# Will this change to a Trainium2 kernel pass its check?

The kernel runs 3 model parts in a row (whispe, codegen350, persimmon) on the 8 cores of one Trainium2 chip. It is written with Tile and Bass and kept as a source tree under src/, which a build step joins into one file. The check builds it, runs it in the instruction-level simulator with the race detector on, and compares the outputs with a reference. The source before the change passes.

## The change

~~~diff
--- a/src/codegen350/hand_over.py
+++ b/src/codegen350/hand_over.py
@@ -2,7 +2,7 @@
 from src.common.landing import partial
 from src.common.params import row
 def load(k):
-    row(k, "c.bdn", k.ins["codegen350_b_down"])
+    row(k, "c.bdn", k.ins["codegen350_b_down"], k.nc.sync)
 def total(k, rows, tiles, bank):
     k.live[f"c.total{rows.start}"] = ps = k.banks.f32("c_sum", bank, 2)
     reduce_rows(k, ps[rows], [(j, partial(k, "e.got", 1024 * j, 1024)) for j in tiles], rows, "c.bdn", (k["w.y"],))
--- a/src/codegen350/norm_in.py
+++ b/src/codegen350/norm_in.py
@@ -4,8 +4,8 @@
 from src.common.params import columns
 from src.common.transpose import BLOCKS, turn_rows
 def load(k):
-    columns(k, "c.ga", k.ins["codegen350_g_a"], BLOCKS)
-    columns(k, "c.ba", k.ins["codegen350_b_a"], BLOCKS)
+    columns(k, "c.ga", k.ins["codegen350_g_a"], BLOCKS, k.nc.scalar)
+    columns(k, "c.ba", k.ins["codegen350_b_a"], BLOCKS, k.nc.scalar)
 def norm(k):
     normalize(k, k.take("c.z"), k["w.total0"], MINE)
 def send(k, bank):
--- a/src/codegen350/rotary.py
+++ b/src/codegen350/rotary.py
@@ -3,7 +3,7 @@
 def load(k):
     angle = k.take("c.angle")
     for i, x in enumerate(("cos", "sin")):
-        k.nc.gpsimd.dma_start(out=angle[:, i], in_=k.ins[f"codegen350_{x}"].rearrange("(j p) n -> p j n", p=PARTS))
+        k.nc.sync.dma_start(out=angle[:, i], in_=k.ins[f"codegen350_{x}"].rearrange("(j p) n -> p j n", p=PARTS))
 def tables(k):
     nc, angle, wide = k.nc, k["c.angle"], k.take("c.wide")
     for i, x in enumerate(("cos", "sin")):
--- a/src/common/consts.py
+++ b/src/common/consts.py
@@ -1,41 +1,39 @@
-import numpy as np
-from src.common.types import ALU, F32, PARTS, SLICE
+from src.common.types import ALU, AXIS, F32, PARTS, SLICE
 EPS = 1e-5
 NEG = -float(2**100)
+HEAD, TURNED = 64, 32
 class Consts:
     def __init__(self, kit):
         nc, self.kit = kit.nc, kit
-        self.ident = self._table("k.ident", np.eye(PARTS))
+        self.ident = kit.take("k.ident")
+        nc.gpsimd.memset(self.ident[:], 1.0)
+        self._where(self.ident, ALU.is_equal, -1, 1, 0.0)
         self.ones = kit.take("k.ones")
         nc.vector.memset(self.ones[:], 1.0)
         kit.take("k.rows")
         self.eps = kit.small.tile([PARTS, 1], F32, name="eps", bufs=1)
         nc.vector.memset(self.eps[:], EPS)
+    def _where(self, tile, op, step, per_partition, fill):
+        self.kit.nc.gpsimd.affine_select(
+            out=tile[:], in_=tile[:], pattern=[[step, PARTS]], compare_op=op, fill=fill, base=0, channel_multiplier=per_partition
+        )
     def late(self):
-        self.select = self._table("k.select", _select())
-        self.swap = self._table("k.swap", _swap())
-        hidden = {"k.mask_q": np.triu(np.ones((PARTS, PARTS)), 1), "k.mask_k": np.tril(np.ones((PARTS, PARTS)), -1)}
-        masks = [self._table(name, values) for name, values in hidden.items()]
-        for mask in masks:
-            self.kit.nc.gpsimd.tensor_scalar(out=mask[:], in0=mask[:], scalar1=NEG, scalar2=None, op0=ALU.mult)
-    def _table(self, name, values):
-        k = self.kit
-        t = k.take(name)
-        flat = np.ascontiguousarray(values, dtype=np.float32).reshape(PARTS, -1)
-        src = k.nc.inline_tensor(flat, name=name.replace(".", "_") + "_f32")
-        dst = t[:] if len(t.shape) == 2 else t[:].rearrange("p a b -> p (a b)")
-        k.nc.gpsimd.dma_start(out=dst, in_=src[:, :])
-        return t
-def _select(tiles=6):
-    s = np.zeros((PARTS, tiles, tiles * SLICE))
-    for p in range(PARTS):
-        for j in range(tiles):
-            s[p, j, j * SLICE + p % SLICE] = 1
-    return s
-def _swap(head=64, turned=32):
-    s = np.zeros((PARTS, PARTS))
-    for base in range(0, PARTS, head):
-        for even in range(base, base + turned, 2):
-            s[even + 1, even], s[even, even + 1] = -1, 1
-    return s
+        nc, k = self.kit.nc, self.kit
+        for name, sign in (("k.mask_q", 1), ("k.mask_k", -1)):
+            nc.gpsimd.memset(k.take(name)[:], 0.0)
+            self._where(k[name], ALU.is_ge, -sign, sign, NEG)
+        self.swap = k.take("k.swap")
+        nc.gpsimd.memset(self.swap[:], 0.0)
+        for base in range(0, PARTS, HEAD):
+            even, odd = (slice(base + i, base + TURNED + i, 2) for i in range(2))
+            nc.gpsimd.tensor_scalar(out=self.swap[:, even], in0=self.ident[:, odd], scalar1=-1.0, scalar2=None, op0=ALU.mult)
+            nc.gpsimd.tensor_copy(out=self.swap[:, odd], in_=self.ident[:, even])
+    def selectors(self):
+        nc, k = self.kit.nc, self.kit
+        self.select = k.take("k.select")
+        nc.vector.memset(self.select[:], 0.0)
+        by_row = self.ident[:].rearrange("p (r t) -> p t r", t=SLICE)
+        for j in range(self.select.shape[1]):
+            out = self.select[:, j, SLICE * j : SLICE * (j + 1)]
+            nc.vector.tensor_reduce(out=out, in_=by_row, axis=AXIS.X, op=ALU.max)
 
--- a/src/common/params.py
+++ b/src/common/params.py
@@ -1,20 +1,21 @@
-from src.common.types import F32, PARTS
+from src.common.types import BF16, F32, PARTS
 ROWS = {
     "p.bdn": (0, 0), "w.bo": (32, 0), "w.bdn": (32, 1024), "c.bdn": (64, 0), "w.bv": (64, 1024),
 }
 ROWS_SHAPE = (65, 2048)
-def columns(k, name, source, n):
-    return _load(k, name, source.rearrange("(p n) -> p n", n=n), n)
+def columns(k, name, source, n, queue=None):
+    _load(k, name, source.rearrange("(p n) -> p n", n=n), [PARTS, n], queue)
 def tall_columns(k, name, source, n):
-    return _load(k, name, source.rearrange("(n p) -> p n", p=PARTS), n)
-def _load(k, name, view, n):
-    out = k.live[name] = k.small.tile([PARTS, n], F32, name=name.replace(".", "_"), bufs=1)
+    _load(k, name, source.rearrange("(n p) -> p n", p=PARTS), [PARTS, n])
+def _load(k, name, view, shape, queue=None):
+    dtype = BF16 if queue else F32
+    out = k.live[name] = k.small.tile(shape, dtype, name=name.replace(".", "_"), bufs=1)
     with k.nc.allow_non_contiguous_dma(reason="small vector"):
-        k.nc.gpsimd.dma_start(out=out[:], in_=view)
-def row(k, name, source):
+        (queue or k.nc.gpsimd).dma_start(out=out[:], in_=view)
+def row(k, name, source, queue):
     p, at = ROWS[name]
     n = source.shape[0]
-    k.nc.gpsimd.dma_start(out=k["k.rows"][p : p + 1, at : at + n], in_=source.rearrange("(o n) -> o n", o=1))
+    queue.dma_start(out=k["k.rows"][p : p + 1, at : at + n], in_=source.rearrange("(o n) -> o n", o=1))
 def add_row(k, out, name, cols, **flags):
     p, at = ROWS[name]
     one = slice(p, p + 1)
--- a/src/persimmon/finish.py
+++ b/src/persimmon/finish.py
@@ -3,7 +3,7 @@
 from src.common.params import row
 from src.persimmon.config import FIRST, FIRST_COLUMN, ROWS, TILES
 def load(k):
-    row(k, "p.bdn", k.ins["persimmon_b_down"])
+    row(k, "p.bdn", k.ins["persimmon_b_down"], k.nc.sync)
 def run(k):
     y, box = k.take("p.y"), k["e.rows2"]
     for half in range(2):
--- a/src/persimmon/norm_in.py
+++ b/src/persimmon/norm_in.py
@@ -1,12 +1,12 @@
 from src.common.landing import hidden
 from src.common.norms import normalize
 from src.common.transpose import BLOCKS, turn_rows
-from src.common.types import F32, PARTS
+from src.common.types import BF16, PARTS
 from src.persimmon.config import ROWS
 def load(k):
     for x in ("g", "b"):
-        t = k.live[f"p.{x}m"] = k.small.tile([PARTS, 2, BLOCKS], F32, name=f"p_{x}m", bufs=1)
-        k.nc.gpsimd.dma_start(out=t[:], in_=k.ins[f"persimmon_{x}_m"].rearrange("(h p k) -> p h k", h=2, k=BLOCKS))
+        t = k.live[f"p.{x}m"] = k.small.tile([PARTS, 2, BLOCKS], BF16, name=f"p_{x}m", bufs=1)
+        k.nc.sync.dma_start(out=t[:], in_=k.ins[f"persimmon_{x}_m"].rearrange("(h p k) -> p h k", h=2, k=BLOCKS))
 def norm(k):
     normalize(k, k.take("p.z"), k[f"c.total{ROWS.start}"], ROWS)
 def send(k, bank):
--- a/src/schedule.py
+++ b/src/schedule.py
@@ -37,19 +37,22 @@
     return [*tables, *landing.BUFFERS, *weights, *w_plan.WORK, *c_plan.WORK, *p_plan.WORK]
 def load(k):
     w_norm.load(k)
-    w_qkv.load(k)
+    for one in (w_qkv.load, w_out.load, w_hand.load, c_norm.load):
+        one(k)
+    k.nc.scalar.preload_act_table_set(EXP_SET)
     k.stream.run(w_plan.LOADS + c_plan.LOADS)
+    for one in (w_up.load, c_up.load, p_up.load):
+        one(k)
+    w_attend.prepare(k)
     k.local_rows(k.take_rows("w.xl", w.MINE), k.ins["whispe_x"], w.TILES)
-    w_attend.prepare(k)
-    for one in (w_out.load, w_up.load, w_hand.load, c_rotary.load, c_norm.load, c_up.load, c_hand.load):
-        one(k)
-    for one in (p_norm.load, p_up.load, p_finish.load):
+    for one in (c_rotary.load, c_hand.load, p_norm.load, p_finish.load):
         one(k)
     k.consts.late()
 def run(k):
     w_norm.run(k, w_qkv.Projections(k).step)
     k.stream.run(p_plan.UP_LOADS)
     w_attend.run(k, lambda: k.stream.run(p_plan.DOWN_LOADS))
+    k.consts.selectors()
     w_out.prepare(k)
     w_out.project(k, w.LEAD, 2)
     warm(k, 7, 10)
--- a/src/whispe/hand_over.py
+++ b/src/whispe/hand_over.py
@@ -2,7 +2,7 @@
 from src.common.landing import partial
 from src.common.params import row
 def load(k):
-    row(k, "w.bdn", k.ins["whispe_b_down"])
+    row(k, "w.bdn", k.ins["whispe_b_down"], k.nc.scalar)
 def total(k, rows, tiles, bank):
     k.live[f"w.total{rows.start}"] = ps = k.banks.f32("w_sum", bank, 2)
     parts = [(j, partial(k, "e.got", 1024 * j, 1024)) for j in tiles]
--- a/src/whispe/norm_in.py
+++ b/src/whispe/norm_in.py
@@ -1,4 +1,4 @@
-from src.common.norms import EXP_SET, gain_bias, inverse_deviation, moments_act, moments_dve, shift_scale
+from src.common.norms import gain_bias, inverse_deviation, moments_act, moments_dve, shift_scale
 from src.common.params import columns
 from src.common.transpose import BLOCKS, turn, warm
 from src.common.types import F32, PARTS
@@ -12,7 +12,6 @@
         (k.nc.sync, k.nc.scalar)[i % 2].dma_start(out=x[:, i, :], in_=src[:, i, :])
     columns(k, "w.ga", k.ins["whispe_g_a"], BLOCKS)
     columns(k, "w.ba", k.ins["whispe_b_a"], BLOCKS)
-    k.nc.scalar.preload_act_table_set(EXP_SET)
 def measure(k, half):
     x = k["w.x"]
     tiles = [x[:, i, :] for i in range(3 * half, 3 * half + 3)]
--- a/src/whispe/out_proj.py
+++ b/src/whispe/out_proj.py
@@ -5,9 +5,9 @@
 from src.common.types import ALU
 from src.whispe.config import MINE
 def load(k):
-    row(k, "w.bo", k.ins["whispe_b_o"])
-    columns(k, "w.gm", k.ins["whispe_g_m"], BLOCKS)
-    columns(k, "w.bm", k.ins["whispe_b_m"], BLOCKS)
+    row(k, "w.bo", k.ins["whispe_b_o"], k.nc.scalar)
+    columns(k, "w.gm", k.ins["whispe_g_m"], BLOCKS, k.nc.scalar)
+    columns(k, "w.bm", k.ins["whispe_b_m"], BLOCKS, k.nc.scalar)
 def prepare(k):
     k.take("w.z")
     for name in ("w.hi", "w.lo"):
--- a/src/whispe/qkv.py
+++ b/src/whispe/qkv.py
@@ -4,7 +4,7 @@
 def load(k):
     tall_columns(k, "w.bq", k.ins["whispe_b_q"], 1)
     tall_columns(k, "w.bk", k.ins["whispe_b_k"], 1)
-    row(k, "w.bv", k.ins["whispe_b_v"])
+    row(k, "w.bv", k.ins["whispe_b_v"], k.nc.scalar)
 class Projections:
     def __init__(self, k):
         self.k, self.ps = k, {}
~~~

## Review

The diff reorders the load phase in src/schedule.py, moves small loads from the gpsimd queue to sync and scalar, and turns consts tables into computed ones with selectors called late. What does src/schedule.py run after load, and which steps come after w_attend.run?

~~~text
$ cat -n src/schedule.py | sed -n '1,80p'
1	from src.codegen350 import attend as c_attend
2	from src.codegen350 import config as c
3	from src.codegen350 import down as c_down
4	from src.codegen350 import ffn_up as c_up
5	from src.codegen350 import hand_over as c_hand
6	from src.codegen350 import norm_in as c_norm
7	from src.codegen350 import plan as c_plan
8	from src.codegen350 import qkv as c_qkv
9	from src.codegen350 import rotary as c_rotary
10	from src.common import landing
11	from src.common.norms import EXP_SET
12	from src.common.transpose import warm
13	from src.persimmon import down as p_down
14	from src.persimmon import ffn_up as p_up
15	from src.persimmon import finish as p_finish
16	from src.persimmon import norm_in as p_norm
17	from src.persimmon import plan as p_plan
18	from src.whispe import attend as w_attend
19	from src.whispe import config as w
20	from src.whispe import ffn_down as w_down
21	from src.whispe import ffn_up as w_up
22	from src.whispe import hand_over as w_hand
23	from src.whispe import norm_in as w_norm
24	from src.whispe import out_proj as w_out
25	from src.whispe import plan as w_plan
26	from src.whispe import qkv as w_qkv
27	STAGES = (
28	    "start", "w.norm", "w.qkv", "w.values", "w.attend", "w.out", "w.up", "w.down", "w.hand", "c.norm", "w.late", "c.qkv", "w.last",
29	    "c.attend", "c.up", "c.down", "c.hand", "p.norm", "c.late", "p.up", "p.down", "p.finish", "end",
30	)
31	LEAD, TRAIL = range(4), range(4, 6)
32	C_LEAD, C_TRAIL = range(2, 4), range(2)
33	def shards():
34	    return {**w_plan.SHARDS, **c_plan.SHARDS, **p_plan.SHARDS}
35	def buffers(tables):
36	    weights = [*w_plan.WEIGHTS, *c_plan.WEIGHTS, *p_plan.WEIGHTS]
37	    return [*tables, *landing.BUFFERS, *weights, *w_plan.WORK, *c_plan.WORK, *p_plan.WORK]
38	def load(k):
39	    w_norm.load(k)
40	    w_qkv.load(k)
41	    k.stream.run(w_plan.LOADS + c_plan.LOADS)
42	    k.local_rows(k.take_rows("w.xl", w.MINE), k.ins["whispe_x"], w.TILES)
43	    w_attend.prepare(k)
44	    for one in (w_out.load, w_up.load, w_hand.load, c_rotary.load, c_norm.load, c_up.load, c_hand.load):
45	        one(k)
46	    for one in (p_norm.load, p_up.load, p_finish.load):
47	        one(k)
48	    k.consts.late()
49	def run(k):
50	    w_norm.run(k, w_qkv.Projections(k).step)
51	    k.stream.run(p_plan.UP_LOADS)
52	    w_attend.run(k, lambda: k.stream.run(p_plan.DOWN_LOADS))
53	    w_out.prepare(k)
54	    w_out.project(k, w.LEAD, 2)
55	    warm(k, 7, 10)
56	    w_out.norm(k, w.LEAD)
57	    w_out.send(k, w.LEAD, 4, "e.h0", "w.hl0")
58	    w_out.project(k, w.TRAIL, 0)
59	    warm(k, 7, 10)
60	    w_out.norm(k, w.TRAIL)
61	    w_out.send(k, w.TRAIL, 4, "e.h1", "w.hl1")
62	    c_rotary.tables(k)
63	    w_up.run(k, w.LEAD, "e.h0", 4, 2)
64	    w_down.run(k, LEAD, (0, 2, 4, 6), lambda j: j != 0 and w_down.send(k, 0 if j == 1 else j, j + 1))
65	    w_up.run(k, w.TRAIL, "e.h1", 0, 4, later=True)()
66	    k.nc.scalar.preload_act_table_set(EXP_SET)
67	    k.take_rows("w.y", w.MINE)
68	    w_hand.total(k, w.LEAD, LEAD, 2)
69	    c_norm.norm(k)
70	    w_down.run(k, TRAIL, (4, 6), lambda j: None)
71	    c_norm.send(k, 0)
72	    w_down.send(k, 4, 6)
73	    w_hand.store(k, w.LEAD)
74	    c_attend.prepare(k)
75	    k.take_rows("c.y", c.MINE.stop)
76	    warm(k, 7, 16)
77	    c_qkv.project(k, 4)
78	    store_lead = c_up.run(k, c.LEAD, 0)
79	    c_qkv.values(k, 7)
80	    w_hand.total(k, w.TRAIL, TRAIL, 2)
~~~

Schedule lines 49 to 62 put w_norm.run, UP_LOADS, w_attend.run before w_out.prepare, and the new selectors call falls between; c_rotary.tables follows at line 62. Hazards named: dtype of k.rows and c.angle on queues that cannot cast, k.select bytes shared with another live tile, and readers of select before selectors. Where are these tables defined, placed and read in src/?

~~~text
$ grep -rnE 'k\.(rows|select|swap|ident|mask_q|mask_k|ones)\b|c\.(angle|wide)|consts\.|ROWS_SHAPE|\.(select|swap|ident)\b' src
src/main.py:9:from src.common.params import ROWS_SHAPE
src/main.py:14:    Buffer("k.ident", (128, 128), BF16, "start", "end"),
src/main.py:15:    Buffer("k.select", (128, 6, 96), BF16, "start", "end"),
src/main.py:16:    Buffer("k.swap", (128, 128), BF16, "start", "end"),
src/main.py:17:    Buffer("k.mask_q", (128, 128), BF16, "start", "end"),
src/main.py:18:    Buffer("k.mask_k", (128, 128), BF16, "start", "end"),
src/main.py:19:    Buffer("k.ones", (128, 512), BF16, "start", "end"),
src/main.py:20:    Buffer("k.rows", ROWS_SHAPE, BF16, "start", "end"),
src/schedule.py:48:    k.consts.late()
src/common/params.py:5:ROWS_SHAPE = (65, 2048)
src/common/params.py:17:    k.nc.gpsimd.dma_start(out=k["k.rows"][p : p + 1, at : at + n], in_=source.rearrange("(o n) -> o n", o=1))
src/common/params.py:21:    rhs = k["k.rows"][one, at + cols.start : at + cols.stop]
src/common/params.py:22:    k.nc.tensor.matmul(out, lhsT=k.consts.ones[one, : out.shape[0]], rhs=rhs, **flags)
src/common/transpose.py:4:    k.nc.tensor.matmul(out, lhsT=src, rhs=k.consts.ident[rows, rows], start=True, stop=True)
src/common/transpose.py:18:        k.nc.tensor.matmul(ps[:, 0, :], lhsT=k.consts.ones[:, :128], rhs=k.consts.ones[:], start=True, stop=True)
src/common/consts.py:8:        self.ident = self._table("k.ident", np.eye(PARTS))
src/common/consts.py:9:        self.ones = kit.take("k.ones")
src/common/consts.py:11:        kit.take("k.rows")
src/common/consts.py:15:        self.select = self._table("k.select", _select())
src/common/consts.py:16:        self.swap = self._table("k.swap", _swap())
src/common/consts.py:17:        hidden = {"k.mask_q": np.triu(np.ones((PARTS, PARTS)), 1), "k.mask_k": np.tril(np.ones((PARTS, PARTS)), -1)}
src/common/finish.py:6:    nc, sel = k.nc, k.consts.select
src/common/finish.py:11:            nc.tensor.matmul(ps[:, n, :], lhsT=k.consts.ident[:, rows], rhs=one[:, wide], start=False, stop=False)
src/common/attention.py:30:            nc.tensor.matmul(ps[:, 0, tile], lhsT=k.consts.ident[:], rhs=k["k.mask_q"][:], start=False, stop=True)
src/common/attention.py:40:                k.nc.tensor.matmul(out, lhsT=self.nmax[c][:, h, i : i + 1], rhs=k.consts.ident[:], start=True, stop=True)
src/common/attention.py:53:                nc.tensor.matmul(at[:, :PARTS], lhsT=k.consts.ident[:], rhs=k["k.mask_k"][:], start=False, stop=True)
src/common/norms.py:26:    k.nc.scalar.activation(out=rstd[rows, :], in_=mv[rows, :, 1], func=ACT.Ln, bias=k.consts.eps[rows, :])
src/whispe/out_proj.py:21:        nc.tensor.matmul(out, lhsT=k.consts.ident[:, rows], rhs=k["w.xl"][:, cols], start=False, stop=False)
src/codegen350/plan.py:20:    Buffer("c.angle", (128, 2, 4, 16), BF16, "start", "w.out"),
src/codegen350/plan.py:21:    Buffer("c.wide", (128, 2, 4, 128), BF16, "w.out", "w.out"),
src/codegen350/rotary.py:4:    angle = k.take("c.angle")
src/codegen350/rotary.py:8:    nc, angle, wide = k.nc, k["c.angle"], k.take("c.wide")
src/codegen350/rotary.py:18:            nc.tensor.transpose(ps[:, j, :], wide[:, i, j, :], k.consts.ident[:])
src/codegen350/rotary.py:23:    nc.tensor.matmul(ps[:, 0, :], lhsT=k.consts.swap[:], rhs=raw, start=True, stop=True)
src/codegen350/qkv.py:25:        nc.tensor.transpose(vt[:, j, :], k["c.raw"][:, 2, PARTS * j : PARTS * (j + 1)], k.consts.ident[:])
~~~

The tables are bfloat16 buffers living start to end in src/main.py lines 14 to 20; select is read in src/common/finish.py line 6, masks in src/common/attention.py, swap in src/codegen350/rotary.py line 23. Open: whether the changed bfloat16 parameter tiles fit their readers. Where are the gain and bias tiles read?

~~~text
$ grep -rnE '\b[wcp]\.(ga|ba|gm|bm|bq|bk|xl|bup|bu)\b|\.small\b|def (take|take_rows|local_rows|gain_bias|shift_scale|turn|turn_rows|run|prepare|load)\b|p\.\{x\}m' src
src/schedule.py:38:def load(k):
src/schedule.py:42:    k.local_rows(k.take_rows("w.xl", w.MINE), k.ins["whispe_x"], w.TILES)
src/schedule.py:49:def run(k):
src/common/params.py:11:    out = k.live[name] = k.small.tile([PARTS, n], F32, name=name.replace(".", "_"), bufs=1)
src/common/transpose.py:2:def turn(k, out, z, rows, block):
src/common/transpose.py:5:def turn_rows(k, name, bank, out, z, rows, send=None):
src/common/kit.py:15:    def take(self, name):
src/common/kit.py:18:    def take_rows(self, name, used):
src/common/kit.py:24:    def local_rows(self, tile, source, tiles):
src/common/arena.py:40:    def take(self, name):
src/common/stream.py:12:    def run(self, loads):
src/common/consts.py:12:        self.eps = kit.small.tile([PARTS, 1], F32, name="eps", bufs=1)
src/common/attention.py:22:            self.nmax[c] = k.small.tile([PARTS, 2, 2], BF16, name=f"{self.tag}_nmax{c}", bufs=1)
src/common/attention.py:65:        rec = k.small.tile([PARTS, CHUNK], F32, name=f"{self.tag}_rec")
src/common/attention.py:79:    def prepare(self):
src/common/norms.py:5:    mv = k.small.tile([PARTS, len(xs), 2], F32, name="ln_mv")
src/common/norms.py:11:    stats = k.small.tile([PARTS, n, 6], F32, name="ln_stats")
src/common/norms.py:17:    sums = k.small.tile([PARTS, 3], F32, name="ln_sums")
src/common/norms.py:25:    rstd = k.small.tile([PARTS, mv.shape[1]], F32, name="ln_rstd")
src/common/norms.py:29:def shift_scale(k, z, x, mv, rstd, i, rows):
src/common/norms.py:37:    shift = k.small.tile([PARTS, 1], F32, name="ln_shift")
src/common/norms.py:45:def gain_bias(k, out, turned, gain, bias, engine):
src/whispe/ffn_down.py:3:def run(k, tiles, banks, then):
src/whispe/ffn_up.py:6:def load(k):
src/whispe/ffn_up.py:7:    tall_columns(k, "w.bup", k.ins["whispe_b_up"], HIDDEN // 128)
src/whispe/ffn_up.py:8:def run(k, rows, landing, bank, group, later=False):
src/whispe/ffn_up.py:13:        k.nc.scalar.activation(out=out, in_=pre, func=ACT.Gelu_apprx_tanh, bias=k["w.bup"][:, m : m + 1])
src/whispe/ffn_up.py:16:        k, "w_up", h, k["w.wup"], positions, bank, group, emit, lambda kb: scale_block(k, h, kb, k["w.gm"], k["w.bm"]), later
src/whispe/norm_in.py:8:def load(k):
src/whispe/norm_in.py:13:    columns(k, "w.ga", k.ins["whispe_g_a"], BLOCKS)
src/whispe/norm_in.py:14:    columns(k, "w.ba", k.ins["whispe_b_a"], BLOCKS)
src/whispe/norm_in.py:19:    mv = k.small.tile([PARTS, 3, 2], F32, name=f"w_mv{half}", bufs=1)
src/whispe/norm_in.py:32:    gain_bias(k, h[:, fb, cols], ps[:, 0, :HALF], k["w.ga"][:, fb : fb + 1], k["w.ba"][:, fb : fb + 1], engine)
src/whispe/norm_in.py:40:def run(k, then):
src/whispe/hand_over.py:4:def load(k):
src/whispe/plan.py:19:    Buffer("w.xl", (128, 1024), BF16, "start", "w.out"),
src/whispe/out_proj.py:7:def load(k):
src/whispe/out_proj.py:9:    columns(k, "w.gm", k.ins["whispe_g_m"], BLOCKS)
src/whispe/out_proj.py:10:    columns(k, "w.bm", k.ins["whispe_b_m"], BLOCKS)
src/whispe/out_proj.py:11:def prepare(k):
(72 lines in all)
~~~

Gain and bias are read in src/common/norms.py line 45 gain_bias (whispe norm_in line 32) and in scale_block, called at src/whispe/ffn_up.py line 16 for w.gm and w.bm, which the change makes bfloat16; the listing shows 40 of its 72 lines. Which engine instruction uses these columns in norms.py, and with what operand role?

~~~text
$ cat -n src/common/norms.py | sed -n '1,70p'
1	from src.common.types import ACT, ALU, F32, PARTS
2	EXP_SET = "natural_log_exp_and_others"
3	CHUNK = 512
4	def moments(k, xs, rows):
5	    mv = k.small.tile([PARTS, len(xs), 2], F32, name="ln_mv")
6	    for i, x in enumerate(xs):
7	        moments_dve(k, x, mv[rows, i, :], rows)
8	    return mv
9	def moments_dve(k, x, mv, rows):
10	    nc, n = k.nc, x.shape[-1] // CHUNK
11	    stats = k.small.tile([PARTS, n, 6], F32, name="ln_stats")
12	    for c in range(n):
13	        nc.vector.bn_stats(out=stats[rows, c, :], in_=x[rows, c * CHUNK : (c + 1) * CHUNK])
14	    nc.vector.bn_aggr(out=mv, in_=stats[rows, :, :])
15	def moments_act(k, x, mv, junk):
16	    nc, inv = k.nc, 1.0 / x.shape[-1]
17	    sums = k.small.tile([PARTS, 3], F32, name="ln_sums")
18	    total, minus, squares = (sums[:, i : i + 1] for i in range(3))
19	    nc.scalar.activation(out=junk, in_=x, func=ACT.Identity, accum_out=total)
20	    nc.scalar.activation(out=minus, in_=total, func=ACT.Identity, scale=-inv)
21	    nc.scalar.activation(out=junk, in_=x, func=ACT.Square, bias=minus, accum_out=squares)
22	    nc.scalar.activation(out=mv[:, 0:1], in_=total, func=ACT.Identity, scale=inv)
23	    nc.scalar.activation(out=mv[:, 1:2], in_=squares, func=ACT.Identity, scale=inv)
24	def inverse_deviation(k, mv, rows):
25	    rstd = k.small.tile([PARTS, mv.shape[1]], F32, name="ln_rstd")
26	    k.nc.scalar.activation(out=rstd[rows, :], in_=mv[rows, :, 1], func=ACT.Ln, bias=k.consts.eps[rows, :])
27	    k.nc.scalar.activation(out=rstd[rows, :], in_=rstd[rows, :], func=ACT.Exp, scale=-0.5)
28	    return rstd
29	def shift_scale(k, z, x, mv, rstd, i, rows):
30	    k.nc.vector.tensor_scalar(
31	        out=z[rows, :], in0=x[rows, :], scalar1=mv[rows, i, 0:1], scalar2=rstd[rows, i : i + 1], op0=ALU.subtract, op1=ALU.mult
32	    )
33	def normalize(k, z, ps, rows):
34	    nc = k.nc
35	    mv = moments(k, [ps[:].rearrange("p a b -> p (a b)")], rows)
36	    rstd = inverse_deviation(k, mv, rows)
37	    shift = k.small.tile([PARTS, 1], F32, name="ln_shift")
38	    nc.vector.scalar_tensor_tensor(
39	        out=shift[rows, :], in0=mv[rows, 0, 0:1], scalar=-1.0, in1=rstd[rows, :], op0=ALU.mult, op1=ALU.mult
40	    )
41	    nc.vector.tensor_scalar(
42	        out=z[rows, :CHUNK], in0=ps[rows, 0, :], scalar1=mv[rows, 0, 0:1], scalar2=rstd[rows, :], op0=ALU.subtract, op1=ALU.mult
43	    )
44	    nc.scalar.activation(out=z[rows, CHUNK:], in_=ps[rows, 1, :], func=ACT.Identity, bias=shift[rows, :], scale=rstd[rows, :])
45	def gain_bias(k, out, turned, gain, bias, engine):
46	    if engine == "act":
47	        k.nc.scalar.activation(out=out, in_=turned, func=ACT.Identity, bias=bias, scale=gain)
48	    else:
49	        k.nc.vector.tensor_scalar(out=out, in0=turned, scalar1=gain, scalar2=bias, op0=ALU.mult, op1=ALU.add)
~~~

In the listing before norms.py, scale_block is named at src/whispe/ffn_up.py line 16 but its definition was not shown. Where is scale_block defined, and which other lines read c.ga or p.gm?

~~~text
$ grep -rnE 'scale_block|c\.ga|c\.ba|p\.gm|p\.bm|gain|to_broadcast|broadcast' src
src/common/ffn.py:2:def scale_block(k, h, kb, gain, bias):
src/common/ffn.py:5:        out=at, in0=at, scalar1=gain[:, kb : kb + 1], scalar2=bias[:, kb : kb + 1], op0=ALU.mult, op1=ALU.add
src/common/exchange.py:7:        inc = self.handle.remote_dma_broadcast_einops(dst, src, remote_sem=sem, **how)
src/common/norms.py:45:def gain_bias(k, out, turned, gain, bias, engine):
src/common/norms.py:47:        k.nc.scalar.activation(out=out, in_=turned, func=ACT.Identity, bias=bias, scale=gain)
src/common/norms.py:49:        k.nc.vector.tensor_scalar(out=out, in0=turned, scalar1=gain, scalar2=bias, op0=ALU.mult, op1=ALU.add)
src/whispe/ffn_up.py:1:from src.common.ffn import scale_block, up
src/whispe/ffn_up.py:16:        k, "w_up", h, k["w.wup"], positions, bank, group, emit, lambda kb: scale_block(k, h, kb, k["w.gm"], k["w.bm"]), later
src/whispe/norm_in.py:1:from src.common.norms import EXP_SET, gain_bias, inverse_deviation, moments_act, moments_dve, shift_scale
src/whispe/norm_in.py:32:    gain_bias(k, h[:, fb, cols], ps[:, 0, :HALF], k["w.ga"][:, fb : fb + 1], k["w.ba"][:, fb : fb + 1], engine)
src/persimmon/ffn_up.py:9:    gain, bias = (k[f"p.{x}m"][:, half, fb : fb + 1] for x in "gb")
src/persimmon/ffn_up.py:12:        out=out, in0=hidden(k, "e.h1", 32)[:, :, fb, :], scalar1=gain, scalar2=bias, op0=ALU.mult, op1=ALU.add
src/codegen350/norm_in.py:7:    columns(k, "c.ga", k.ins["codegen350_g_a"], BLOCKS)
src/codegen350/norm_in.py:8:    columns(k, "c.ba", k.ins["codegen350_b_a"], BLOCKS)
src/codegen350/qkv.py:3:from src.common.ffn import scale_block
src/codegen350/qkv.py:10:        scale_block(k, h, kb, k["c.ga"], k["c.ba"])
~~~

norms.py line 47 and 49 show gain and bias as activation or tensor_scalar operands for the w.ga path, whose tiles stay float32; src/common/ffn.py line 5 and src/persimmon/ffn_up.py line 12 use the now bfloat16 w.gm, c.ga and p.gm columns as scalar1 and scalar2. Which engine runs scale_block, line 2?

~~~text
$ cat -n src/common/ffn.py | sed -n '1,45p'
1	from src.common.types import ALU, PARTS, SLICE
2	def scale_block(k, h, kb, gain, bias):
3	    at = h[:, :, kb, :]
4	    k.nc.vector.tensor_scalar(
5	        out=at, in0=at, scalar1=gain[:, kb : kb + 1], scalar2=bias[:, kb : kb + 1], op0=ALU.mult, op1=ALU.add
6	    )
7	def up(k, name, h, w, hid, bank, group, emit, before=None, later=False):
8	    stores = []
9	    blocks, rows = h.shape[2], h.shape[3]
10	    n = 8 * rows
11	    per = 512 // n
12	    for first in range(0, hid.shape[1], group):
13	        ps = k.banks.f32(name, bank + first // per, group // per)
14	        at = [ps[:, i // per, n * (i % per) : n * (i % per + 1)] for i in range(group)]
15	        for kb in range(blocks):
16	            if before and first == 0:
17	                before(kb)
18	            for i, m in enumerate(range(first, first + group)):
19	                k.nc.tensor.matmul(
20	                    at[i], lhsT=w[:, kb, PARTS * m : PARTS * (m + 1)], rhs=h[:, :, kb, :],
21	                    start=kb == 0 and i % per == 0, stop=kb == blocks - 1, skip_group_check=per > 1,
22	                )
23	        for i, m in enumerate(range(first, first + group)):
24	            own = hid[:, m, :].rearrange("p (j s t) -> p s j t", s=8, t=SLICE)
25	            stores.append((m, own, at[i].rearrange("p (s j t) -> p s j t", s=8, t=SLICE)))
26	        if not later:
27	            while stores:
28	                emit(*stores.pop(0))
29	    def store():
30	        for one in stores:
31	            emit(*one)
32	    return store
33	def down_tile(k, name, bank, pairs, j, out):
34	    for n in range(out.shape[1] // 512):
35	        ps, at = k.banks.f32(name, bank + n), slice(512 * n, 512 * (n + 1))
36	        for i, (left, right) in enumerate(pairs):
37	            k.nc.tensor.matmul(
38	                ps[:, 0, :], lhsT=left[:, PARTS * j : PARTS * (j + 1)], rhs=right[:, at], start=i == 0, stop=i == len(pairs) - 1
39	            )
40	        if n % 2:
41	            k.nc.scalar.copy(out=out[:, at], in_=ps[:, 0, :])
42	        else:
43	            k.nc.vector.tensor_copy(out=out[:, at], in_=ps[:, 0, :])
~~~

src/common/ffn.py line 4 answers: nc.vector.tensor_scalar takes gain and bias as scalar1 and scalar2 with op0 mult and op1 add; lines 3 to 6 show no data type, and src/common/params.py in the diff makes the tiles bfloat16. Does the library demand float32 for a per-partition scalar operand of tensor_scalar, and where does it check it?

~~~text
$ grep -rnE '(scalar1?2?|scalar_ap|bias|imm|ptr)[a-z_0-9.()]*dtype|(must be|expected|requires?|needs?)[^"]*(float32|fp32|FP32)|(float32|fp32)[^"]*scalar' lib/concourse
(library or docs, not printed)
~~~

The grep pointed to lib/concourse/bass.py lines 1271 to 1273, an assertion on the data type and shape of a scalar operand, and showed no such line naming tensor_scalar. Which instruction does that assertion guard, and does it cover the bfloat16 columns that the change hands to tensor_scalar?

~~~text
$ cat -n lib/concourse/bass.py | sed -n '1225,1290p'
(library or docs, not printed)
~~~

Lines 1271 to 1273 of lib/concourse/bass.py guard an integer addition that takes whole-word pointers, so they do not decide tensor_scalar on the vector engine. Still open is whether tensor_scalar takes bfloat16 scalar columns. Which lines of the docs state what tensor_scalar accepts as a per-partition scalar operand, or how it reads one that is not float32?

~~~text
$ grep -rnE 'def tensor_scalar\b|(scalar[12]?|operand0|operand1|per-partition)[^|]{0,80}(bf16|bfloat16|BF16|float32|fp32|f32|dtype)|(bf16|bfloat16|BF16|fp32|float32|f32)[^|]{0,40}(scalar1|scalar2|scalar pointer|per-partition scalar|scalar operand)' docs
(library or docs, not printed)
~~~

The grep pointed to docs/trainium-docs/engines/02-vector-engine.md lines 21 to 26, which treat per-partition scalars of tensor_scalar and want both slots of one data type; the pairs w.gm with w.bm, c.ga with c.ba and p.gm with p.bm are each bfloat16 now. Do the lines around it limit which data types such a scalar may have?

~~~text
$ cat -n docs/trainium-docs/engines/02-vector-engine.md | sed -n '10,50p'
(library or docs, not printed)
~~~

Those lines answer: a per-partition scalar of tensor_scalar on Vector or GpSimd may be bfloat16, converted on load, if both slots share the type. Still open: source types on queues that do not cast, and a table whose bytes are shared. Does src/main.py, named for the tables at lines 14 to 20, show the input types, the small pool and the order of Consts, load and run?

~~~text
$ cat -n src/main.py | sed -n '1,75p'
1	from concourse import mybir
2	from src import schedule
3	from src.common import landing
4	from src.common.arena import Arena, Buffer
5	from src.common.banks import Banks
6	from src.common.consts import Consts
7	from src.common.exchange import Exchange, open_exchange
8	from src.common.kit import Kit
9	from src.common.params import ROWS_SHAPE
10	from src.common.stream import Stream
11	from src.common.types import BF16
12	ORDERED = {mybir.EngineType.PE, mybir.EngineType.Activation, mybir.EngineType.DVE}
13	TABLES = [
14	    Buffer("k.ident", (128, 128), BF16, "start", "end"),
15	    Buffer("k.select", (128, 6, 96), BF16, "start", "end"),
16	    Buffer("k.swap", (128, 128), BF16, "start", "end"),
17	    Buffer("k.mask_q", (128, 128), BF16, "start", "end"),
18	    Buffer("k.mask_k", (128, 128), BF16, "start", "end"),
19	    Buffer("k.ones", (128, 512), BF16, "start", "end"),
20	    Buffer("k.rows", ROWS_SHAPE, BF16, "start", "end"),
21	]
22	def input_shard_spec():
23	    return schedule.shards()
24	def tile_stack_whispe_codegen350_persimmon_kernel(tc, ins, outs):
25	    with tc.sbuf_pool(name="arena", bufs=1) as sbuf, tc.sbuf_pool(name="small", bufs=2) as small, tc.psum_pool(name="banks", bufs=1) as psum:
26	        k = Kit(tc, tc.nc, ins, outs, Arena(sbuf, schedule.buffers(TABLES), schedule.STAGES), Banks(psum), small)
27	        k.stream = Stream(k)
28	        with open_exchange(tc, landing.allocate(k), landing.SENDS) as handle, tc.manual_schedule(engines=ORDERED):
29	            k.exchange = Exchange(k, handle)
30	            k.consts = Consts(k)
31	            schedule.load(k)
32	            schedule.run(k)
~~~

src/main.py lines 12 and 28 keep PE, Activation and DVE in program order, lines 30 to 32 run Consts, load, run, and each table spans start to end; input types were not shown. The diff drops the gpsimd queue for some biases and gains and for cos and sin into bfloat16 tiles, so source types decide. Which types does reference.py give these inputs?

~~~text
$ cat -n reference.py | sed -n '1,80p'
1	"""3 layers in a row; each one after the first takes a block of the output before it, and every output is returned.
2	1. One Whisper-medium encoder layer on 768 positions.
3	2. One CodeGen-350M layer on a 512-token prompt.
4	3. The MLP half of one Persimmon-style 1B layer on 256 tokens.
5	"""
6	import jax
7	import jax.numpy as jnp
8	kernel_name = 'stack_whispe_codegen350_persimmon'
9	
10	def _draw(key, shape, scale, shift):
11	    return (shift + scale * jax.random.normal(key, shape, jnp.float32)).astype(jnp.bfloat16)
12	
13	def _angles(first, count, width, base):
14	    steps = base ** (-jnp.arange(0, width, 2, dtype=jnp.float32) / width)
15	    return jnp.arange(first, first + count, dtype=jnp.float32)[:, None] * steps[None, :]
16	
17	def setup_inputs():
18	    ks = jax.random.split(jax.random.key(0), 38)
19	    return {'whispe_x': _draw(ks[0], (768, 1024), 1.0, 0.0), 'whispe_g_a': _draw(ks[1], (1024,), 0.1, 1.0), 'whispe_b_a': _draw(ks[2], (1024,), 0.1, 0.0), 'whispe_w_q': _draw(ks[3], (1024, 1024), 0.040625, 0.0), 'whispe_b_q': _draw(ks[4], (1024,), 0.1, 0.0), 'whispe_w_k': _draw(ks[5], (1024, 1024), 0.040625, 0.0), 'whispe_b_k': _draw(ks[6], (1024,), 0.1, 0.0), 'whispe_w_v': _draw(ks[7], (1024, 1024), 0.03125, 0.0), 'whispe_b_v': _draw(ks[8], (1024,), 0.1, 0.0), 'whispe_w_o': _draw(ks[9], (1024, 1024), 0.0625, 0.0), 'whispe_b_o': _draw(ks[10], (1024,), 0.1, 0.0), 'whispe_g_m': _draw(ks[11], (1024,), 0.1, 1.0), 'whispe_b_m': _draw(ks[12], (1024,), 0.1, 0.0), 'whispe_w_up': _draw(ks[13], (1024, 4096), 0.03125, 0.0), 'whispe_b_up': _draw(ks[14], (4096,), 0.1, 0.0), 'whispe_w_down': _draw(ks[15], (4096, 1024), 0.015625, 0.0), 'whispe_b_down': _draw(ks[16], (1024,), 0.1, 0.0), 'codegen350_g
20	
21	def _ln(v, gain, bias, eps):
22	    c = v - jnp.mean(v, axis=-1, keepdims=True)
23	    return c * jax.lax.rsqrt(jnp.mean(c * c, axis=-1, keepdims=True) + eps) * gain + bias
24	
25	def _turn_codegen350(v, cos, sin):
26	    n = cos.shape[-1]
27	    even, odd, rest = (v[..., 0:2 * n:2].copy(), v[..., 1:2 * n:2].copy(), v[..., 2 * n:].copy())
28	    both = jnp.stack([even * cos - odd * sin, odd * cos + even * sin], axis=-1)
29	    return jnp.concatenate([both.reshape(*v.shape[:-1], 2 * n), rest], axis=-1)
30	
31	def _whispe(x, g_a, b_a, w_q, b_q, w_k, b_k, w_v, b_v, w_o, b_o, g_m, b_m, w_up, b_up, w_down, b_down):
32	    x, g_a, b_a, w_q, b_q, w_k, b_k, w_v, b_v, w_o, b_o, g_m, b_m, w_up, b_up, w_down, b_down = (a.astype(jnp.float32) for a in (x, g_a, b_a, w_q, b_q, w_k, b_k, w_v, b_v, w_o, b_o, g_m, b_m, w_up, b_up, w_down, b_down))
33	    h = _ln(x, g_a, b_a, 1e-05)
34	    q = (h @ w_q + b_q).reshape(768, 16, 1, 64)
35	    k = (h @ w_k + b_k).reshape(768, 16, 64)
36	    val = (h @ w_v + b_v).reshape(768, 16, 64)
37	    s = jnp.einsum('tkge,rke->kgtr', q, k) * 0.125
38	    mix = jnp.einsum('kgtr,rke->tkge', jax.nn.softmax(s, axis=-1), val).reshape(768, 1024)
39	    y = mix @ w_o + b_o
40	    x = x + y
41	    h = _ln(x, g_m, b_m, 1e-05)
42	    pre = h @ w_up + b_up
43	    hid = jax.nn.gelu(pre, approximate=True)
44	    y = hid @ w_down + b_down
45	    x = x + y
46	    return x.astype(jnp.bfloat16)
47	
48	def _codegen350(x, g_a, b_a, w_q, w_k, w_v, w_o, w_up, b_up, w_down, b_down, cos, sin):
49	    x, g_a, b_a, w_q, w_k, w_v, w_o, w_up, b_up, w_down, b_down, cos, sin = (a.astype(jnp.float32) for a in (x, g_a, b_a, w_q, w_k, w_v, w_o, w_up, b_up, w_down, b_down, cos, sin))
50	    h = _ln(x, g_a, b_a, 1e-05)
51	    q = (h @ w_q).reshape(512, 16, 1, 64)
52	    k = (h @ w_k).reshape(512, 16, 64)
53	    val = (h @ w_v).reshape(512, 16, 64)
54	    q = _turn_codegen350(q, cos[:, None, None, :], sin[:, None, None, :])
55	    k = _turn_codegen350(k, cos[:, None, :], sin[:, None, :])
56	    s = jnp.einsum('tkge,rke->kgtr', q, k) * 0.125
57	    gap = jnp.arange(512)[:, None] - jnp.arange(512)[None, :]
58	    s = jnp.where(gap >= 0, s, -jnp.inf)
59	    mix = jnp.einsum('kgtr,rke->tkge', jax.nn.softmax(s, axis=-1), val).reshape(512, 1024)
60	    att = mix @ w_o
61	    pre = h @ w_up + b_up
62	    hid = jax.nn.gelu(pre, approximate=True)
63	    ff = hid @ w_down + b_down
64	    x = x + att + ff
65	    return x.astype(jnp.bfloat16)
66	
67	def _persimmon(x, g_m, b_m, w_up, b_up, w_down, b_down):
68	    x, g_m, b_m, w_up, b_up, w_down, b_down = (a.astype(jnp.float32) for a in (x, g_m, b_m, w_up, b_up, w_down, b_down))
69	    h = _ln(x, g_m, b_m, 1e-05)
70	    pre = h @ w_up + b_up
71	    hid = jnp.square(jnp.maximum(pre, 0.0))
72	    y = hid @ w_down + b_down
73	    x = x + y
74	    return x.astype(jnp.bfloat16)
75	
76	def reference(whispe_x, whispe_g_a, whispe_b_a, whispe_w_q, whispe_b_q, whispe_w_k, whispe_b_k, whispe_w_v, whispe_b_v, whispe_w_o, whispe_b_o, whispe_g_m, whispe_b_m, whispe_w_up, whispe_b_up, whispe_w_down, whispe_b_down, codegen350_g_a, codegen350_b_a, codegen350_w_q, codegen350_w_k, codegen350_w_v, codegen350_w_o, codegen350_w_up, codegen350_b_up, codegen350_w_down, codegen350_b_down, codegen350_cos, codegen350_sin, persimmon_g_m, persimmon_b_m, persimmon_w_up, persimmon_b_up, persimmon_w_down, persimmon_b_down):
77	    y0 = _whispe(whispe_x, whispe_g_a, whispe_b_a, whispe_w_q, whispe_b_q, whispe_w_k, whispe_b_k, whispe_w_v, whispe_b_v, whispe_w_o, whispe_b_o, whispe_g_m, whispe_b_m, whispe_w_up, whispe_b_up, whispe_w_down, whispe_b_down)
78	    y1 = _codegen350(y0[:512, :1024], codegen350_g_a, codegen350_b_a, codegen350_w_q, codegen350_w_k, codegen350_w_v, codegen350_w_o, codegen350_w_up, codegen350_b_up, codegen350_w_down, codegen350_b_down, codegen350_cos, codegen350_sin)
79	    y2 = _persimmon(jnp.concatenate([y1[256:, :], y1[256:, :1024]], axis=1), persimmon_g_m, persimmon_b_m, persimmon_w_up, persimmon_b_up, persimmon_w_down, persimmon_b_down)
80	    return (y0, y1, y2)
~~~

reference.py line 11 draws in float32 and casts to bfloat16, and line 19 uses it for the inputs shown up to whispe_b_down; the types of the codegen350 and persimmon inputs lie beyond the cut, so bfloat16 is only likely for them. The question is whether the changed kernel builds, runs without a hazard and matches the reference.

## Verdict

1. The change moves small loads to the sync and scalar queues, stores w.gm, w.bm, c.ga, c.ba, p.gm and p.bm as bfloat16, computes the tables on chip, and fills k.select after w_attend.run.
2. Casting: gpsimd loaded these vectors before. reference.py lines 11 and 19 make the whispe inputs bfloat16, matching k.rows (src/main.py line 20) and the new tiles. The cos, sin and later inputs are cut off there; bfloat16 is likely, so this stays open.
3. Scalar operands: src/common/ffn.py lines 4 to 5 pass bfloat16 gain and bias to nc.vector.tensor_scalar. The vector engine page allows that when both slots share a type, and both do.
4. Values: affine_select, likely keeping where the comparison holds, gives the identity, NEG for column above row in k.mask_q and below in k.mask_k. Swap gives -1 at (odd, even) and 1 at (even, odd). The maximum over r gives select a 1 at p % SLICE. These equal the old tables.
5. Select: src/common/finish.py line 6 reads it. selectors() comes before w_out.prepare and w_hand.total. Whether w_attend reaches finish.py was not read; likely not.
6. Placement and order: src/main.py lines 14 to 20 keep tables from start to end, so sharing is unlikely; lines 12 and 28 keep DVE in program order. Arena, stream and kit code was not read, so queue blocking stays open but unlikely.
7. The greatest risk, bfloat16 scalars, comes out permitted.

Forecast: passes.

## The check

~~~text
tile_stack_whispe_codegen350_persimmon.py: 40 modules, 1174 lines
Relative error of output 0 in the simulator: 3.464e-03
Relative error of output 1 in the simulator: 4.918e-03
Relative error of output 2 in the simulator: 5.700e-03
1 passed
~~~

## What the pass rests on

The check printed 1 passed with relative errors 3.464e-03, 4.918e-03 and 5.700e-03, so bfloat16 inputs and columns were accepted. In src/common/params.py the diff makes _load give a tile bfloat16 when a queue is passed and float32 otherwise. Where does the library decide whether a DMA started on the sync or scalar queue may change the data type?

~~~text
$ grep -rnE '(dma|DMA|gpsimd|SWDGE|swdge).{0,60}\bcast|\bcast.{0,60}(dma|DMA|gpsimd|SWDGE|swdge)|imm_dtype|same dtype' lib/concourse/bass.py
(nothing)
~~~

The grep of lib/concourse/bass.py printed nothing, so that file has no line in those words on casting DMA, and the question stays open. The pages in docs/ describe the queues. Which page and lines say whether a DMA from the sync or scalar queue may turn bfloat16 into float32?

~~~text
$ grep -rnE '(dma|DMA|gpsimd|GpSimd|SWDGE|queue).{0,80}\b([Cc]ast|CAST|dtype)|\b([Cc]ast|CAST|dtype).{0,80}(dma|DMA|SWDGE|queue)' docs
(library or docs, not printed)
~~~

The grep pointed to docs/trainium-docs/engines/05-dma-engines.md lines 394, 396 and 509: a transfer that changes the type belongs to the gpsimd queue, and the sync and scalar queues reject it. The inputs shown in reference.py line 19 are bfloat16, w.gm and w.bm among them. Does the build refuse the kernel once their tiles on the scalar queue are float32?

The move of w.bo, w.gm, w.bm and the codegen350 gains off the gpsimd queue rests on destination tiles of the same type as the inputs. In src/common/params.py, _load picks bfloat16 whenever a queue is passed. With float32 there, the loads of w.gm and w.bm in src/whispe/out_proj.py become casting transfers on the scalar queue, which does hardware descriptor generation and rejects a change of type. The kernel should be refused while it is traced, before any core runs; w.bo goes into k.rows and is not touched by this line.

~~~diff
--- a/src/common/params.py
+++ b/src/common/params.py
@@ -8,7 +8,7 @@
 def tall_columns(k, name, source, n):
     _load(k, name, source.rearrange("(n p) -> p n", p=PARTS), [PARTS, n])
 def _load(k, name, view, shape, queue=None):
-    dtype = BF16 if queue else F32
+    dtype = F32
     out = k.live[name] = k.small.tile(shape, dtype, name=name.replace(".", "_"), bufs=1)
     with k.nc.allow_non_contiguous_dma(reason="small vector"):
         (queue or k.nc.gpsimd).dma_start(out=out[:], in_=view)
~~~

Likely refused at the build: an error at the dma_start in _load of src/common/params.py, reached from w_out.load, should say that a DMA with a type change needs the gpsimd queue. No core should run and no error figure should be printed.

~~~text
tile_stack_whispe_codegen350_persimmon.py: 40 modules, 1174 lines
src/main.py:31: in tile_stack_whispe_codegen350_persimmon_kernel
src/schedule.py:41: in schedule__load
src/whispe/out_proj.py:9: in whispe_out_proj__load
src/common/params.py:7: in common_params__columns
src/common/params.py:14: in common_params___load
E   ValueError: only gpsimd can initiate dmas that cast (dtypes that differ, or float32r to float32r), but attempted to cast in_=AP(tensor=DRamTensorHandle(name='whispe_g_m', shape=VecI64([1024]), dtype=dt.bfloat16, base_partition=0, manual_sbuf_range=None, manual_base_name=None, donated_from=None), offset=0, ap=[[8, 128], [1, 8]], const_val=None, runtime_checks=(), dep_tracking_offset=None) to out=AP(tensor=Tile(name='w_gm_137', shape=VecI64([128, 8]), dtype=dt.float32, base_partition=0, manual_sbuf_range=None, manual_base_name=None, donated_from=None), offset=0, ap=[[8, 128], [1, 8]], const_val=None, runtime_checks=(), dep_tracking_offset=None)
1 failed
~~~

## Why

In the changed src/common/params.py, `_load` gives a tile bfloat16 when a queue is passed and float32 otherwise. The w.gm load in src/whispe/out_proj.py, moved to the scalar queue, thus copies bfloat16 `whispe_g_m` without a cast. With float32 there, the build stopped at that load with a ValueError saying that only gpsimd can initiate DMAs that cast. The changed kernel passed the check. That pass covers the bfloat16 scalars in `scale_block`, the computed tables, the later `selectors()` call and the other moved loads together; no run isolates any of these.

To carry away: bfloat16 `whispe_g_m` went into a float32 tile through gpsimd in the source before the change and into a bfloat16 tile through the scalar queue in the version that passed, while a float32 tile on the scalar queue was refused.

Read before the verdict: src/schedule.py:1-80, src/common/norms.py:1-70, src/common/ffn.py:1-45, lib/concourse/bass.py:1225-1290, docs/trainium-docs/engines/02-vector-engine.md:10-50, src/main.py:1-75, reference.py:1-80.
